# Will this change to a Trainium2 kernel pass its check?

The kernel runs 3 model parts in a row (t5enc, olmod, granited) on the 8 cores of one Trainium2 chip. It is written with Tile and Bass and kept as a source tree under src/, which a build step joins into one file. The check builds it, runs it in the instruction-level simulator with the race detector on, and compares the outputs with a reference. The source before the change passes.

## The change

~~~diff
--- a/src/granited/config.py
+++ b/src/granited/config.py
@@ -11,7 +11,7 @@
 LANES = {0: 6}
 PIECE = 1024
 O_BEHIND = (4, 0, 0)
-HOLDS = {8: 3, 13: 4, 33: 5, 38: 6, 48: 7, 54: 8, 71: 9, 76: 10, 88: 11, 94: 12, 112: 13}
+HOLDS = {}
 SPEC = {
     "g_m": (None, EVERY),
     "w_q": (None, None, EVERY),
--- a/src/granited/plan.py
+++ b/src/granited/plan.py
@@ -17,12 +17,12 @@
     L.pk, L.ps = L.arena.banks("granited keys"), L.arena.banks("granited")
 def slots(L, a, b, c, d, e, f):
     ring = lambda *places: Ring(L.arena.tile, places)
-    L.k_ring, L.kv_ring = ring(*b.slots(SLOT, 2)), ring(b.take(SLOT))
-    q1, last, q0 = a.take(2 * SLOT), a.take(SLOT), a.take(2 * SLOT)
-    late = e.slots(SLOT, 6)
+    L.k_ring, L.kv_ring = ring(*c.slots(SLOT, 2)), ring(c.take(SLOT))
+    q0, q1, last = c.take(2 * SLOT), a.take(2 * SLOT), a.take(SLOT)
+    late = [*e.slots(SLOT, 6), *a.slots(SLOT, 2)]
     kt0, v0 = e.take(KT), e.take(2 * SLOT)
-    gate_up = [b.take(SLOT), a.take(SLOT), e.take(SLOT), *d.slots(SLOT, 8), a.take(SLOT)]
-    L.gu_ring, L.d_ring = ring(*gate_up, *late[:3]), ring(*c.slots(SLOT, 5), *late[3:])
+    gate_up = [*b.slots(SLOT, 4), a.take(SLOT), e.take(SLOT), *d.slots(SLOT, 8), a.take(SLOT)]
+    L.gu_ring, L.d_ring = ring(*gate_up), ring(*late)
     L.q_ring, L.v_ring = ring(q0, q1), ring(v0, d.take(2 * SLOT))
     L.o_ring = ring(f.hi - 2 * SLOT)
     return last, kt0
--- a/src/granited/steps.py
+++ b/src/granited/steps.py
@@ -7,8 +7,8 @@
 from src.granited import attn, consts, loads, mlp, plan, qkv, residual
 from src.granited.config import B, OWN
 from src.olmod.rows import bf16_rows
-def block(L, others):
-    return Block([*L.landings, *others], len(L.landings) + 1)
+def block(L):
+    return Block(L.landings, len(L.landings))
 def take_x(L, rows):
     L.rows = rows
     own_columns(L.kit, L.x_own[:], rows, OWN)
@@ -50,6 +50,7 @@
         "open_x": lambda: residual.open_x(L, L.before.x1t),
         "first_x": lambda: residual.first_x(L, bf16_rows(L.before.d_all), L.before.diag),
         "load_early": lambda: loads.until(L, 0, "q"),
+        "load_gate_up": lambda n: loads.until(L, 0, f"gu{n}"),
         "load": lambda l: loads.until(L, l, "d3"),
         "tables": lambda: preload(L.nc, LN_EXP),
         "keys": keys,
--- a/src/olmod/config.py
+++ b/src/olmod/config.py
@@ -22,9 +22,9 @@
 NT = 4
 NR = NG // NT
 NEG = -(2.0**100)
-WARM_A, WARM_B, WARM_Z, WARM_X = 0, 4, 0, 2
+WARM_A, WARM_B, WARM_Z, WARM_X = 0, 4, 9, 2
 EARLY, SHORT, LANES, PIECE = 3, 512, 5, KIB
-LAST_UP_HOLD, DOWN_HOLDS = 1, (1, 2, 2, 2, 2, 2)
+LAST_UP_HOLD, DOWN_HOLDS = 2, (0, 0, 3, 0, 0, 0)
 SPEC = {
     "w_q": (None, EVERY),
     "w_k": (None, EVERY),
--- a/src/schedule.py
+++ b/src/schedule.py
@@ -22,28 +22,28 @@
     F01 X2 F02 F03 X3 F04 O4 O5 X4 X5
 """
 FEED_FORWARD = """
-    olmod.allocate olmod.load_keys:8 olmod.load_qkv olmod.load_keys:12 olmod.load_values:1 olmod.rows
-    L1 G:0,2 C2 G:2,4 C3 G:4,5 J0 D0 part:0 C4 L2 L3 G:5,7 C5 L4 L5 J1 G:7,9 olmod.masks
+    sent load_down olmod.allocate olmod.load_qkv olmod.load_keys:12 olmod.load_values:1 olmod.rows
+    L1 G:0,2 C:2,3 G:2,4 C:4,5 G:4,5 J0 D0 L2 L3 part:0 G:5,7 L4 L5 J1 G:7,9 olmod.masks
     olmod.keys:0 J2 G:9,11 Z0 olmod.keys:1 J3 J4 G:11,13 olmod.load_values:5 I0 olmod.x W0 J5
     olmod.keys:2 G:13,15 olmod.turn_x olmod.rotation G:15,16 olmod.queries G:16,17 olmod.squares olmod.gain
     olmod.new_values olmod.load_output olmod.load_gate_up:2 olmod.no_tokens olmod.place_values
-    olmod.keys:3 G:17,19 olmod.rotate olmod.keys:4 G:19,21 olmod.load_values:9 olmod.keys:5
-    G:21,23 olmod.keys:6,7 G:23,25 olmod.load_values:12 olmod.load_gate_up:6 olmod.keys:8,9
-    olmod.tables olmod.norm_qk olmod.keys:10 olmod.place_qk olmod.keys:11 olmod.scores olmod.late
+    olmod.keys:3 G:17,19 olmod.rotate olmod.keys:4 G:19,21 olmod.load_values:9 olmod.keys:5 G:21,23
+    olmod.keys:6 G:23,25 olmod.load_values:12 olmod.load_gate_up:6 D1 part:1 olmod.keys:7,8 D2 part:2
+    olmod.tables olmod.norm_qk olmod.keys:9 Z1 D3 olmod.place_qk olmod.keys:10 Z2 olmod.keys:11 olmod.scores olmod.late
 """
 OLMOD = """
-    load_gate_up:15 softmax t5enc.D:1,0,3 weights t5enc.D:1,3,4 t5enc.part:1 values load_gate_up:16 load_down
-    mix t5enc.Z1 t5enc.D2 granited.allocate granited.vectors output t5enc.part:2 t5enc.D3 granited.constants
-    granited.own_gains granited.rope residual t5enc.part:3 residual_rows t5enc.Z2 hidden granited.load_early
-    down t5enc.D4 t5enc.Z3 settle sum granited.load:0 t5enc.part:4 granited.open_x t5enc.D5
-    granited.keys:0,0,1,2,3 norm t5enc.part:5
+    load_gate_up:15 t5enc.part:3 softmax weights values load_gate_up:16 load_down
+    mix t5enc.Z3 t5enc.D4 granited.allocate granited.vectors output t5enc.part:4 t5enc.D5 granited.load_early
+    granited.constants granited.own_gains granited.rope residual t5enc.part:5 residual_rows t5enc.Z4 hidden
+    granited.load_gate_up:3 down t5enc.Z5 granited.load_gate_up:7 settle sum t5enc.rows granited.load:0 granited.open_x
+    granited.keys:0,0,1,2,3 granited.idle:4 norm granited.first_x result:0 granited.project:0 result:1 granited.x
 """
 GRANITED = """
-    first_x olmod.result:0 project:0 olmod.result:1 x attend:0 t5enc.Z4 idle:9 out:0 t5enc.Z5 idle:16
-    load:1 mlp:0 t5enc.rows tables idle:10 down:0 next:1 keys:1,0,1,2,3 idle:4 project:1 attend:1 idle:16
-    out:1 idle:16
+    attend:0 idle:16 out:0 idle:16
+    load:1 mlp:0 tables idle:10 down:0 next:1 keys:1,0,1,2,3 idle:4 project:1 attend:1 idle:16
+    t5enc.W1 t5enc.W2 out:1 idle:16
     load:2 mlp:1 tables idle:10 down:1 next:2 keys:2,0,1,2,3 idle:4 project:2 attend:2
-    t5enc.W1 t5enc.W2 t5enc.W3 t5enc.W4 t5enc.W5 idle:9 out:2 idle:9 mlp:2 idle:9 down:2
+    t5enc.W3 t5enc.W4 t5enc.W5 idle:9 out:2 idle:9 mlp:2 idle:9 down:2
 """
 def program(kit, t5, ol, gr):
     ex, arena = kit.ex, kit.arena
@@ -66,9 +66,9 @@
         run("t5enc", FIRST_HIDDEN)
         t5.ring, t5.down_ring, t5.sums_ring = (arena.banks(f"t5enc {n}") for n in ("ffn", "down", "sums"))
         run("t5enc", FEED_FORWARD)
-    with ex.block(olmod.block(ol, plan.late_landings(t5), 5)):
+    with ex.block(olmod.block(ol, plan.late_landings(t5), 4)):
         run("olmod", OLMOD)
-    with ex.block(granited.block(gr, [t5.pair])):
+    with ex.block(granited.block(gr)):
         run("granited", GRANITED)
         see_all(kit.tc, kit.nc.sync, kit.stream.log, ex.log)
         run("granited", "finish")
--- a/src/t5enc/config.py
+++ b/src/t5enc/config.py
@@ -13,7 +13,7 @@
 N_SN, N_PB, N_PT = 2, 4, 8
 N_XY = 3
 N_HID = 5
-ALL_DVE = (1,)
+EARLY_SUMS = 3
 N_LAND = 2
 SLICES = ((0, 2), (2, 4), (4, 5))
 ORDER = [(1, j) for j in range(NF)] + [(i, j) for j in range(NF) for i in range(2, NT)]
--- a/src/t5enc/down.py
+++ b/src/t5enc/down.py
@@ -3,7 +3,7 @@
 from src.common.exchange import SLICES
 from src.common.layout import span
 from src.common.routes import on_rank0
-from src.t5enc.config import ALL_DVE, D, DC, N_HID, NF
+from src.t5enc.config import D, DC, N_HID, NF
 from src.t5enc.plan import late_slots, out_late, out_slot, out_view, part_out, part_view
 WIDE = 512
 def down(L, i, lo=0, hi=D // WIDE):
@@ -12,8 +12,7 @@
         for j in range(NF):
             hid, w = L.hid[i % N_HID][:, span(j, 1)], L.w_d[:, j, span(q, 1, WIDE)]
             L.nc.tensor.matmul(bank[:], hid, w, start=j == 0, stop=j == NF - 1)
-        copy = L.nc.vector.tensor_copy if i in ALL_DVE else copier(L.nc, q + 1)
-        copy(part_out(L, i)[:, span(q, 1, WIDE)], bank[:])
+        copier(L.nc, q + 1)(part_out(L, i)[:, span(q, 1, WIDE)], bank[:])
 def send(L, i):
     L.ex.scatter(("part", i), part_view(L, i), part_out(L, i), SLICES)
 def residual(L, i):
--- a/src/t5enc/loads.py
+++ b/src/t5enc/loads.py
@@ -27,12 +27,13 @@
         L.w_o, ins["w_o"][:, :].rearrange("(r p j) n -> p r j n", p=P, j=2),
         L.w_o[:].rearrange("p (r j) n -> p r j n", j=2),
     )
-    down = by_tile(ins["w_down"])
     s.run("t5_ffn", [
         w_o,
         *(hidden(L, n, m, name) for n in range(len(SLICES)) for m, name in enumerate(("w_gate", "w_up"))),
-        *(Load(L.w_d, down[:, lo:hi, :], L.w_d[:, lo:hi, :]) for lo, hi in ((0, 3), (3, NF))),
     ])
+def down(L):
+    w = by_tile(L.ins["w_down"])
+    L.stream.run("t5_down", [Load(L.w_d, w[:, j, :], L.w_d[:, j, :], hold=1, lanes=3, piece=1024) for j in range(NF)])
 def hidden(L, n, m, name):
     lo, hi = SLICES[n]
     return Load(L.w_gu[n], by_tile(L.ins[name])[:, :, span(lo, hi - lo)], L.w_gu[n][:, m])
--- a/src/t5enc/plan.py
+++ b/src/t5enc/plan.py
@@ -2,7 +2,7 @@
 from src.common.base import BF16, F32, KIB, N_CORES, P
 from src.common.exchange import Block
 from src.t5enc.config import (
-    DC, DH, HEADS, KT_D, N_HID, N_LAND, N_PB, N_PT, N_SN, N_XY, NF, NT, SLICES, SSQ_GROUPS, STRIP, T, D,
+    DC, DH, EARLY_SUMS, HEADS, KT_D, N_HID, N_LAND, N_PB, N_PT, N_SN, N_XY, NF, NT, SLICES, SSQ_GROUPS, STRIP, T, D,
 )
 MIX_O = 0
 PART_O = 0
@@ -52,7 +52,7 @@
     L.v = z("v", [NT, HEADS, DH + 1])
     L.flip = z("flip", [P])
     L.g_a, L.g_af, L.g_m = z("g_a", [KT_D]), z("g_af", [KT_D], F32), z("g_m", [2])
-    L.ssx, L.rstd, L.split = z("ssx", [NT], F32), z("rstd", [NT], F32), z("split", [2 * NT])
+    L.ssx, L.rstd, L.split = z("ssx", [NT], F32), z("rstd", [NT], F32), z("split", [NT, 2])
     L.nmax = z("nmax", [2 * 2 * NT], F32)
     L.rinv = z("rinv", [NT, HEADS], F32)
     z.next = z.hi - 32
@@ -62,10 +62,10 @@
     L.gu = [z(f"gu{n}", [2 * P]) for n in range(3)]
     L.gl = [z(f"gl{n}", [P]) for n in range(3)]
     L.rb2 = [z(f"rb2_{n}", [P], F32) for n in range(N_HID)]
-    L.sst = [cut(L.land, SST_O + n * 8 * 32 * 2, [8, 32]) for n in range(2)]
+    L.sst = cut(L.land, SST_O, [2, 8, 32])
     L.sum = cut(L.land, SUM_O, [DC], F32)
     L.ssq = [sums(f"ssq_in{n}", [8 * 32 * len(group)]) for n, group in enumerate(SSQ_GROUPS)]
-    L.ssq2, L.rstd2, L.split2 = sums("ssq2", [8 * NT], F32), sums("rstd2", [NT], F32), sums("split2", [2 * NT])
+    L.ssq2, L.rstd2, L.split2 = sums("ssq2", [NT, 8], F32), sums("rstd2", [NT], F32), sums("split2", [NT, 2])
 def attention_banks(L):
     a = L.arena
     L.pt_bank, (L.o_bank,), L.s = a.fixed("t5enc exps"), a.fixed("t5enc products"), a.fixed("t5enc scores", 1024)
@@ -73,11 +73,11 @@
 def block(L):
     L.mix01 = L.arena.tile("mix01", [P, 2 * 8 * 2 * P], BF16, L.at_k)
     free = [L.land[:, LAND // 2 - 16 :], L.mix01[:]]
-    return Block([*free, *(t[:] for t in (*L.xy, *L.ssq))], 2 * NT + len(SSQ_GROUPS) + 3)
+    return Block([*free, *(t[:] for t in (*L.xy, *L.ssq))], 2 * NT + len(SSQ_GROUPS) + EARLY_SUMS + 2)
 def next_landing(L, n):
     return cut(L.ssq[0], 0, [n], F32)[0:N_CORES]
 def late_landings(L):
-    return [L.land[:, PART_O // 2 : (PART_O + N_LAND * 4 * KIB) // 2]]
+    return [L.land[:, PART_O // 2 : (PART_O + N_LAND * 4 * KIB) // 2], L.pair]
 def mix_view(L, i):
     return cut(L.mix01, 4 * KIB * i, [8, 2 * P]) if i < 2 else cut(L.land, MIX_O + 4 * KIB * (i - 2), [8, 2 * P])
 def xy_view(L, i):
--- a/src/t5enc/qkv.py
+++ b/src/t5enc/qkv.py
@@ -25,7 +25,7 @@
     scale(8 + acts, 16)
 def row_stats(L, i):
     squares(L.nc, L.junk[:], L.x[i][:], accum_out=L.ssx[:, i : i + 1])
-    rstd_of(L, L.ssx[:, i : i + 1], L.rstd[:, i : i + 1], L.split[:, 2 * i : 2 * i + 2])
+    rstd_of(L, L.ssx[:, i : i + 1], L.rstd[:, i : i + 1], L.split[:, i : i + 1, :])
 def project_qk(L, which, i):
     bank = L.ring.bank()
     w, xt = L.w_qkv[which], L.xt[:, :, i * P : (i + 1) * P]
--- a/src/t5enc/stats.py
+++ b/src/t5enc/stats.py
@@ -4,23 +4,24 @@
 from src.t5enc.config import D, N_HID, RMS_EPS
 from src.t5enc.plan import ssq_view
 def rstd_of(L, ssq, rstd, split=None):
-    by_pow(L.nc, rstd, ssq, RMS_EPS, D, L.mhalf[:, 0:1])
+    by_pow(L.nc, rstd, ssq, RMS_EPS, D, L.mhalf[:, 0:1].broadcast_to([P, rstd.shape[1]]))
     if split is not None:
-        two_summands(L.nc.gpsimd, split[:, 0:1], split[:, 1:2], rstd)
+        two_summands(L.nc.gpsimd, split[:, :, 0], split[:, :, 1], rstd)
 def row_broadcast(L, split, out_row):
     bank = L.ring.bank()
     column_to_rows(L.nc, bank[:, 0:P], [split[:, n : n + 1] for n in range(2)], L.const.ident[:])
     L.nc.vector.tensor_copy(out_row, bank[:, 0:P])
 def ffn_columns(L, i):
-    L.nc.vector.transpose(L.sst[i % 2], ssq_view(L, i))
-def ffn_stats(L, i):
-    part, n = L.sst[i % 2].rearrange("p r c -> p c r")[:, 0, :], 8
+    L.nc.vector.transpose(L.sst[:, i % 2], ssq_view(L, i))
+def ffn_stats(L, i, tiles=1):
+    lo, n = i % 2, 8
+    part = L.sst[:, lo : lo + tiles, :, 0]
     while n > 1:
         n //= 2
-        total = L.ssq2[:, 8 * i + n : 8 * i + 2 * n]
-        L.nc.gpsimd.tensor_tensor(total, part[:, 0:n], part[:, n : 2 * n], ALU.add)
+        total = L.ssq2[:, i : i + tiles, n : 2 * n]
+        L.nc.gpsimd.tensor_tensor(total, part[:, :, 0:n], part[:, :, n : 2 * n], ALU.add)
         part = total
-    rstd_of(L, part, L.rstd2[:, i : i + 1], L.split2[:, 2 * i : 2 * i + 2])
+    rstd_of(L, part[:, :, 0], L.rstd2[:, i : i + tiles], L.split2[:, i : i + tiles, :])
 def ffn_row(L, i):
-    row_broadcast(L, L.split2[:, 2 * i : 2 * i + 2], L.rb2[i % N_HID][:])
+    row_broadcast(L, L.split2[:, i, :], L.rb2[i % N_HID][:])
 
--- a/src/t5enc/steps.py
+++ b/src/t5enc/steps.py
@@ -42,7 +42,7 @@
         "B": lambda n: idle(L.nc, L.ring.bank(), L.const.zeros, n),
         "T": lambda i: qkv.transpose_x(L, i),
         "U": lambda i: qkv.row_stats(L, i),
-        "R": lambda i: stats.row_broadcast(L, L.split[:, 2 * i : 2 * i + 2], L.rb[:, span(i, 1)]),
+        "R": lambda i: stats.row_broadcast(L, L.split[:, i, :], L.rb[:, span(i, 1)]),
         "K": project_k,
         "E": lambda i: evacs.pop(0)(),
         "Q": lambda i: qkv.project_qk(L, 0, i)(),
@@ -91,12 +91,15 @@
             columns(1)
         if j == NF - 1:
             later.pop()()
-    def columns(i):
-        stats.ffn_columns(L, i)
-        stats.ffn_stats(L, i)
+    def columns(*tiles):
+        for i in tiles:
+            stats.ffn_columns(L, i)
+        stats.ffn_stats(L, tiles[0], len(tiles))
     return {
         "F": lambda ij: up(*divmod(ij, 10)),
         "C": columns,
+        "load_down": lambda: loads.down(L),
+        "sent": lambda: L.stream.payload_sent(),
         "L": lambda i: stats.ffn_row(L, i),
         "G": lambda n, m: ffn.ffn_unit(L, ORDER[n:m]),
         "D": lambda i, *banks: down.down(L, i, *banks),
~~~

## Review

The diff moves Granited slots, merges T5 sums, splits the down load and shifts block boundaries. Which files make up src/, and where do they sit?

~~~text
$ wc -l src/*
     1 src/NAME
   206 src/build.py
    57 src/common/arena.py
    14 src/common/base.py
    25 src/common/constants.py
    22 src/common/evacuate.py
    68 src/common/exchange.py
    10 src/common/handover.py
    16 src/common/kit.py
    16 src/common/layout.py
    36 src/common/matmul.py
    30 src/common/memory.py
    29 src/common/norms.py
    11 src/common/order.py
    19 src/common/rope.py
    13 src/common/routes.py
     9 src/common/script.py
    11 src/common/section.py
    21 src/common/softmax.py
    54 src/common/stream.py
    69 src/granited/attn.py
    26 src/granited/config.py
    30 src/granited/consts.py
    55 src/granited/loads.py
    41 src/granited/mlp.py
    69 src/granited/plan.py
    61 src/granited/qkv.py
    76 src/granited/residual.py
    64 src/granited/steps.py
    17 src/main.py
    57 src/olmod/attn.py
    42 src/olmod/config.py
    47 src/olmod/consts.py
    55 src/olmod/down.py
    64 src/olmod/loads.py
    20 src/olmod/mlp.py
    87 src/olmod/plan.py
    62 src/olmod/qkv.py
    54 src/olmod/residual.py
    22 src/olmod/rows.py
    91 src/olmod/steps.py
    74 src/schedule.py
    51 src/t5enc/attn.py
    31 src/t5enc/config.py
    41 src/t5enc/down.py
    60 src/t5enc/ffn.py
    41 src/t5enc/loads.py
   107 src/t5enc/plan.py
    63 src/t5enc/qkv.py
    25 src/t5enc/stats.py
   111 src/t5enc/steps.py
    41 src/t5enc/wo.py
  2422 total
~~~

The list shows src/ split into common, t5enc, olmod and granited, with src/schedule.py at 74 lines. How does src/schedule.py order the blocks and the three scripts before the change?

~~~text
$ cat -n src/schedule.py | sed -n '1,74p'
1	from src.common.handover import keep_rows
2	from src.common.order import see_all
3	from src.common.script import Runner
4	from src.granited import steps as granited
5	from src.granited.config import B as GRANITED_ROWS
6	from src.olmod import steps as olmod
7	from src.olmod.config import B as OLMOD_ROWS
8	from src.t5enc import plan
9	from src.t5enc import steps as t5enc
10	START = """
11	    B6 T0 U0 B1 T1 U1 B1 K0 T2 R0 K1 E0 R1 U2 E1 T3 K2 R2 E2 U3 T4 K3 R3 U4 E3 T5 K4 R4 K5 E4 U5
12	    R5 E5 Q0 V0
13	"""
14	ATTENTION = """
15	    S0 Q2 S1 Q1 P0 V5 S2 V1 P1 V4 S3 V3 P2 S4 V2 P3 S5 A0 Q3 A1 N0 P4 M0 A2 P5 S6 Q4 S7 A3 N1
16	    Q5 P6 M1 S8 A4 Y0 P7 A5 S9 N2 O0 P8 A6 X0 S10 H1 A7 M2 N3 P9 S11 O1
17	"""
18	LAST_ATTENTION = """
19	    A8 M3 A9 N4 P10 Y3 P11 X1 M4 A10 A11 F00 N5 O2 O3 M5
20	"""
21	FIRST_HIDDEN = """
22	    F01 X2 F02 F03 X3 F04 O4 O5 X4 X5
23	"""
24	FEED_FORWARD = """
25	    olmod.allocate olmod.load_keys:8 olmod.load_qkv olmod.load_keys:12 olmod.load_values:1 olmod.rows
26	    L1 G:0,2 C2 G:2,4 C3 G:4,5 J0 D0 part:0 C4 L2 L3 G:5,7 C5 L4 L5 J1 G:7,9 olmod.masks
27	    olmod.keys:0 J2 G:9,11 Z0 olmod.keys:1 J3 J4 G:11,13 olmod.load_values:5 I0 olmod.x W0 J5
28	    olmod.keys:2 G:13,15 olmod.turn_x olmod.rotation G:15,16 olmod.queries G:16,17 olmod.squares olmod.gain
29	    olmod.new_values olmod.load_output olmod.load_gate_up:2 olmod.no_tokens olmod.place_values
30	    olmod.keys:3 G:17,19 olmod.rotate olmod.keys:4 G:19,21 olmod.load_values:9 olmod.keys:5
31	    G:21,23 olmod.keys:6,7 G:23,25 olmod.load_values:12 olmod.load_gate_up:6 olmod.keys:8,9
32	    olmod.tables olmod.norm_qk olmod.keys:10 olmod.place_qk olmod.keys:11 olmod.scores olmod.late
33	"""
34	OLMOD = """
35	    load_gate_up:15 softmax t5enc.D:1,0,3 weights t5enc.D:1,3,4 t5enc.part:1 values load_gate_up:16 load_down
36	    mix t5enc.Z1 t5enc.D2 granited.allocate granited.vectors output t5enc.part:2 t5enc.D3 granited.constants
37	    granited.own_gains granited.rope residual t5enc.part:3 residual_rows t5enc.Z2 hidden granited.load_early
38	    down t5enc.D4 t5enc.Z3 settle sum granited.load:0 t5enc.part:4 granited.open_x t5enc.D5
39	    granited.keys:0,0,1,2,3 norm t5enc.part:5
40	"""
41	GRANITED = """
42	    first_x olmod.result:0 project:0 olmod.result:1 x attend:0 t5enc.Z4 idle:9 out:0 t5enc.Z5 idle:16
43	    load:1 mlp:0 t5enc.rows tables idle:10 down:0 next:1 keys:1,0,1,2,3 idle:4 project:1 attend:1 idle:16
44	    out:1 idle:16
45	    load:2 mlp:1 tables idle:10 down:1 next:2 keys:2,0,1,2,3 idle:4 project:2 attend:2
46	    t5enc.W1 t5enc.W2 t5enc.W3 t5enc.W4 t5enc.W5 idle:9 out:2 idle:9 mlp:2 idle:9 down:2
47	"""
48	def program(kit, t5, ol, gr):
49	    ex, arena = kit.ex, kit.arena
50	    run = Runner({
51	        "t5enc": t5enc.steps(t5),
52	        "olmod": olmod.steps(ol) | {"x": lambda: keep_rows(kit.nc, plan.out_rows(t5, OLMOD_ROWS), ol.xn[:])},
53	        "granited": granited.steps(gr) | {"x": lambda: granited.take_x(gr, ol.res[0:GRANITED_ROWS, :])},
54	    })
55	    t5enc.open_layer(t5)
56	    ol.ss_all, gr.before = plan.next_landing(t5, 2 * OLMOD_ROWS), ol
57	    olmod.open_layer(ol)
58	    run("t5enc", START)
59	    t5enc.late_constants(t5)
60	    with ex.block(plan.block(t5)):
61	        plan.attention_banks(t5)
62	        run("t5enc", ATTENTION)
63	        t5.ring = arena.banks("t5enc last attention")
64	        run("t5enc", LAST_ATTENTION)
65	        t5.ring = arena.banks("t5enc first hidden")
66	        run("t5enc", FIRST_HIDDEN)
67	        t5.ring, t5.down_ring, t5.sums_ring = (arena.banks(f"t5enc {n}") for n in ("ffn", "down", "sums"))
68	        run("t5enc", FEED_FORWARD)
69	    with ex.block(olmod.block(ol, plan.late_landings(t5), 5)):
70	        run("olmod", OLMOD)
71	    with ex.block(granited.block(gr, [t5.pair])):
72	        run("granited", GRANITED)
73	        see_all(kit.tc, kit.nc.sync, kit.stream.log, ex.log)
74	        run("granited", "finish")
~~~

The block counts and landings in the diff depend on the exchange code. How does src/common/exchange.py use the landings and the number given to Block?

~~~text
$ cat -n src/common/exchange.py | sed -n '1,68p'
1	from contextlib import contextmanager
2	from typing import NamedTuple
3	from concourse import mybir
4	from src.common.base import ENG, GROUPS
5	from src.common.order import forget
6	from src.common.routes import per_core
7	SLOTS = "R p f -> S p R f"
8	ONE_ROW = "R p f -> S (R p) f"
9	SLICES = "R p (S f) -> S p R f"
10	class Block(NamedTuple):
11	    landings: list
12	    exchanges: int
13	class Exchange:
14	    def __init__(self, tc):
15	        self.tc, self.nc, self.cc = tc, tc.nc, None
16	        self.log = []
17	    @contextmanager
18	    def block(self, b):
19	        with self.tc.collective(replica_groups=GROUPS, shared_outs=b.landings, sems=b.exchanges) as self.cc:
20	            self.sem, self.owed, self.sent = {}, {}, {}
21	            yield self
22	            assert len(self.sem) == b.exchanges
23	        self.cc = None
24	    def _sem(self, key):
25	        if key not in self.sem:
26	            self.sem[key] = self.cc.sems[len(self.sem)]
27	        return self.sem[key]
28	    def send(self, key, dst, src, pattern=SLOTS, how="repeat"):
29	        inc = self.cc.remote_dma_broadcast_einops(dst, src, remote_sem=self._sem(key), **{how: pattern})
30	        self.owed[key] = self.owed.get(key, 0) + inc
31	        self.sent.setdefault(key, []).append(self.cc.last_trigger)
32	        self.log.append(self.cc.last_trigger.ins.name)
33	    def arrive(self, key, aps, hold=False):
34	        mark = self.cc.wait_inc(self.sem[key], self.owed[key], acquire=aps, block_collective=hold)
35	        self.log.append(mark.ins.name)
36	        return mark
37	    def gather(self, key, dst, src, pattern=SLOTS):
38	        self.send(key, dst, src, pattern)
39	        self._arrive_alone(key, dst)
40	        return dst
41	    def gather_later(self, key, dst, src, pattern=SLOTS):
42	        self.send(key, dst, src, pattern)
43	        return lambda: self.forget_own_send(key, self.arrive(key, [dst], hold=True))
44	    def scatter(self, key, dst, src, pattern):
45	        self.send(key, dst, src, pattern, how="rearrange")
46	        self._arrive_alone(key, dst)
47	    def _arrive_alone(self, key, dst):
48	        self.nc.gpsimd.nop()
49	        self.forget_own_send(key, self.arrive(key, [dst]))
50	    def received(self, key):
51	        return lambda inst: self.forget_own_send(key, inst)
52	    def to_rank0(self, key, place, src, acquire=()):
53	        sem = self._sem(key)
54	        for rank, target, masks in per_core(self.tc, ENG.Pool):
55	            self.cc.remote_dma(
56	                place(rank), src, remote_sem=sem, pid=target.pnc, routing_id=target.rid, dma_engine_mask=masks[rank]
57	            )
58	            if rank == 0:
59	                self.cc.wait_inc(sem, sum(m.bit_count() for m in masks), acquire=list(acquire))
60	    def forget_own_send(self, key, inst):
61	        for trigger in self.sent[key]:
62	            forget(
63	                self.tc, inst, trigger, "the arrivals cover this core's own block",
64	                query=mybir.DependencyQuery.ANY_SYNC,
65	            )
66	    def settle(self, *sources):
67	        for t in sources:
68	            self.nc.gpsimd.memset(t[0:1, 0:1], 0.0)
~~~

The diff reshapes ssq2, split2, sst and split in src/t5enc/plan.py and hands L.pair to Olmod's block. Where do these tiles lie in T5's memory?

~~~text
$ cat -n src/t5enc/plan.py | sed -n '1,80p'
1	from src.common.arena import cut
2	from src.common.base import BF16, F32, KIB, N_CORES, P
3	from src.common.exchange import Block
4	from src.t5enc.config import (
5	    DC, DH, HEADS, KT_D, N_HID, N_LAND, N_PB, N_PT, N_SN, N_XY, NF, NT, SLICES, SSQ_GROUPS, STRIP, T, D,
6	)
7	MIX_O = 0
8	PART_O = 0
9	OUT_O = 4 * KIB
10	SEND_O = 8 * KIB
11	XYRAW_O = 16 * KIB
12	SUM_O = 19 * KIB
13	ROWS_O = 20 * KIB
14	SST_O = ROWS_O + (NT - 1) * DC * 2
15	LAND = 24 * KIB
16	SN_O = 0
17	PB_O = SN_O + N_SN * T * 4
18	PT_O = PB_O + N_PB * T * 2
19	JUNK_O = PT_O
20	SCRATCH = PT_O + N_PT * T * 2
21	def allocate(L):
22	    a = L.arena
23	    L.pair = L.nc.dram_tensor("t5_pair", [P, (NT - 1) * D], BF16)[:, :]
24	    e, f = a.zone("e"), a.zone("f")
25	    L.land, L.scratch = e("land", [LAND // 2]), f("scratch", [SCRATCH // 2])
26	    L.at_k = e.next
27	    w_k, w_q, w_v = (e(name, [KT_D, DC]) for name in ("w_k", "w_q", "w_v"))
28	    L.w_qkv = [w_q, w_k, w_v]
29	    L.xt, L.xyraw = cut(L.land, 0, [KT_D, T]), cut(L.land, XYRAW_O, [2, T])
30	    L.junk = cut(L.scratch, JUNK_O, [D])
31	    x, xy = a.zone("b"), a.zone("b")
32	    L.x = [x(f"x{i}", [D]) for i in range(NT)]
33	    L.xy = [xy(f"xy{i}", [16 * P]) for i in range(NT)]
34	    weights, down = a.zone("d"), a.zone("c")
35	    L.w_gu = [weights(f"w_gu{lo}", [2, KT_D, (hi - lo) * P]) for lo, hi in SLICES]
36	    L.w_d = down("w_d", [NF, D])
37	    attention(L, a.zone("a"))
38	    strips, ffn = a.zone("g"), a.zone("g")
39	    L.bias = [strips(f"bias{h}", [STRIP]) for h in range(HEADS)]
40	    feed_forward(L, ffn, a.zone("h"))
41	def attention(L, z):
42	    L.w_o = z("w_o", [KT_D, DC])
43	    L.qt, L.kt = z("qt", [2, T]), z("kt", [2, T])
44	    L.rb = z("rb", [T], F32)
45	    L.xs, L.xres = z("xs", [NT, DC]), z("xres", [2, T])
46	    L.mixq = [z(f"mixq{n}", [DC]) for n in range(2)]
47	    L.mixt = [z(f"mixt{n}", [2 * P]) for n in range(2)]
48	    L.xyp = [z(f"xyp{n}", [2 * P]) for n in range(N_XY)]
49	    L.sq = [z(f"sq{n}", [2 * P]) for n in range(N_XY)]
50	    L.ssqcol = [z(f"ssqcol{n}", [32]) for n in range(2)]
51	    L.ssqrow = [z(f"ssqrow{n}", [32 * len(group)]) for n, group in enumerate(SSQ_GROUPS)]
52	    L.v = z("v", [NT, HEADS, DH + 1])
53	    L.flip = z("flip", [P])
54	    L.g_a, L.g_af, L.g_m = z("g_a", [KT_D]), z("g_af", [KT_D], F32), z("g_m", [2])
55	    L.ssx, L.rstd, L.split = z("ssx", [NT], F32), z("rstd", [NT], F32), z("split", [2 * NT])
56	    L.nmax = z("nmax", [2 * 2 * NT], F32)
57	    L.rinv = z("rinv", [NT, HEADS], F32)
58	    z.next = z.hi - 32
59	    L.mhalf = z("mhalf", [1], F32)
60	def feed_forward(L, z, sums):
61	    L.hid = [z(f"hid{n}", [NF * P]) for n in range(N_HID)]
62	    L.gu = [z(f"gu{n}", [2 * P]) for n in range(3)]
63	    L.gl = [z(f"gl{n}", [P]) for n in range(3)]
64	    L.rb2 = [z(f"rb2_{n}", [P], F32) for n in range(N_HID)]
65	    L.sst = [cut(L.land, SST_O + n * 8 * 32 * 2, [8, 32]) for n in range(2)]
66	    L.sum = cut(L.land, SUM_O, [DC], F32)
67	    L.ssq = [sums(f"ssq_in{n}", [8 * 32 * len(group)]) for n, group in enumerate(SSQ_GROUPS)]
68	    L.ssq2, L.rstd2, L.split2 = sums("ssq2", [8 * NT], F32), sums("rstd2", [NT], F32), sums("split2", [2 * NT])
69	def attention_banks(L):
70	    a = L.arena
71	    L.pt_bank, (L.o_bank,), L.s = a.fixed("t5enc exps"), a.fixed("t5enc products"), a.fixed("t5enc scores", 1024)
72	    L.ring = a.banks("t5enc attention")
73	def block(L):
74	    L.mix01 = L.arena.tile("mix01", [P, 2 * 8 * 2 * P], BF16, L.at_k)
75	    free = [L.land[:, LAND // 2 - 16 :], L.mix01[:]]
76	    return Block([*free, *(t[:] for t in (*L.xy, *L.ssq))], 2 * NT + len(SSQ_GROUPS) + 3)
77	def next_landing(L, n):
78	    return cut(L.ssq[0], 0, [n], F32)[0:N_CORES]
79	def late_landings(L):
80	    return [L.land[:, PART_O // 2 : (PART_O + N_LAND * 4 * KIB) // 2]]
~~~

SST_O stays within LAND if the new flat cut keeps its size. What do ssq_view, late_slots, out_slot and part_out return in src/t5enc/plan.py?

~~~text
$ cat -n src/t5enc/plan.py | sed -n '80,107p'
80	    return [L.land[:, PART_O // 2 : (PART_O + N_LAND * 4 * KIB) // 2]]
81	def mix_view(L, i):
82	    return cut(L.mix01, 4 * KIB * i, [8, 2 * P]) if i < 2 else cut(L.land, MIX_O + 4 * KIB * (i - 2), [8, 2 * P])
83	def xy_view(L, i):
84	    return L.xy[i][:].rearrange("p (r c) -> p r c", r=8)
85	def part_view(L, i):
86	    return cut(L.land, PART_O + 4 * KIB * (i % N_LAND), [8, DC])
87	def part_out(L, i):
88	    return cut(L.land, SEND_O + 4 * KIB * (i % N_LAND), [D])
89	def weights_of(L, half, k, j):
90	    n = j // 2
91	    return L.w_gu[n][:, half, k, (j - SLICES[n][0]) * P : (j + 1 - SLICES[n][0]) * P]
92	def out_view(L):
93	    return cut(L.land, OUT_O, [8, DC])
94	def out_late(L):
95	    return L.pair.rearrange("p (r c) -> p r c", r=8)
96	def out_slot(L, i):
97	    return cut(L.land, ROWS_O + (i - 1) % (NT - 1) * DC * 2, [DC])
98	def late_slots(L):
99	    return cut(L.land, ROWS_O, [(NT - 1) * DC])
100	def out_rows(L, n):
101	    return out_view(L)[0:n].rearrange("b r c -> b (r c)")
102	def ssq_group(i):
103	    return next(n for n, group in enumerate(SSQ_GROUPS) if i in group)
104	def ssq_view(L, i):
105	    n = ssq_group(i)
106	    view = L.ssq[n][:].rearrange("p (r k c) -> p r k c", r=8, c=32)
107	    return view[:, :, SSQ_GROUPS[n].index(i), :]
~~~

Part:1 lands at land bytes 4K to 8K (PART_O plus 4 KIB) where OUT_O 4 KIB holds out 0. The diff's down-sum hazards hinge on Z, D and W. What do residual, sending and final writes in src/t5enc/down.py touch?

~~~text
$ cat -n src/t5enc/down.py | sed -n '1,41p'
1	from src.common.base import ALU, ENG, P
2	from src.common.evacuate import copier
3	from src.common.exchange import SLICES
4	from src.common.layout import span
5	from src.common.routes import on_rank0
6	from src.t5enc.config import ALL_DVE, D, DC, N_HID, NF
7	from src.t5enc.plan import late_slots, out_late, out_slot, out_view, part_out, part_view
8	WIDE = 512
9	def down(L, i, lo=0, hi=D // WIDE):
10	    for q in range(lo, hi):
11	        bank = L.down_ring.bank()
12	        for j in range(NF):
13	            hid, w = L.hid[i % N_HID][:, span(j, 1)], L.w_d[:, j, span(q, 1, WIDE)]
14	            L.nc.tensor.matmul(bank[:], hid, w, start=j == 0, stop=j == NF - 1)
15	        copy = L.nc.vector.tensor_copy if i in ALL_DVE else copier(L.nc, q + 1)
16	        copy(part_out(L, i)[:, span(q, 1, WIDE)], bank[:])
17	def send(L, i):
18	    L.ex.scatter(("part", i), part_view(L, i), part_out(L, i), SLICES)
19	def residual(L, i):
20	    bank = L.sums_ring.bank()
21	    for m in range(DC // P):
22	        L.nc.tensor.matmul(
23	            bank[:, span(m, 1)], L.xyraw[:, m, span(i, 1)], L.const.ident[:],
24	            start=m == 0, stop=m == 1, skip_group_check=True,
25	        )
26	    L.nc.scalar.copy(out_slot(L, i), bank[:, 0:DC])
27	def total(L, i, lo=0, hi=8):
28	    parts, out, y = part_view(L, i), out_slot(L, i), L.sum
29	    for r in range(lo, hi):
30	        L.nc.vector.tensor_tensor(out if r == 7 else y, y if r else out, parts[:, r, :], ALU.add)
31	    if hi == 8 and i == 0:
32	        L.ex.send(("out", i), out_view(L), out)
33	def arrive_out(L):
34	    L.ex.arrive(("out", 0), [out_view(L)])
35	def send_rows(L):
36	    dst = out_late(L)
37	    L.ex.to_rank0(("out", 1), lambda r: dst[:, r, :], late_slots(L), acquire=[dst])
38	def store_out(L, i):
39	    rows = L.out[i * P : (i + 1) * P, :].rearrange("p (r c) -> p r c", r=8)
40	    src = out_late(L)[:, :, span(i - 1, 1, DC)] if i else out_view(L)
41	    on_rank0(L.tc, ENG.SP, lambda: L.nc.sync.dma_start(out=rows, in_=src))
~~~

What do C, D, Z, I, W, part, rows and J do in src/t5enc/steps.py?

~~~text
$ cat -n src/t5enc/steps.py | sed -n '78,111p'
78	def feed_forward_steps(L):
79	    later = [lambda: None]
80	    def up(i, j):
81	        if j == 0:
82	            stats.ffn_columns(L, 0)
83	            stats.ffn_stats(L, 0)
84	        activate, gate = ffn.ffn_up(L, i, j)
85	        if j == 0:
86	            stats.ffn_row(L, 0)
87	        later.pop()()
88	        activate()
89	        later.append(gate)
90	        if j == 2:
91	            columns(1)
92	        if j == NF - 1:
93	            later.pop()()
94	    def columns(i):
95	        stats.ffn_columns(L, i)
96	        stats.ffn_stats(L, i)
97	    return {
98	        "F": lambda ij: up(*divmod(ij, 10)),
99	        "C": columns,
100	        "L": lambda i: stats.ffn_row(L, i),
101	        "G": lambda n, m: ffn.ffn_unit(L, ORDER[n:m]),
102	        "D": lambda i, *banks: down.down(L, i, *banks),
103	        "part": lambda i: down.send(L, i),
104	        "J": lambda i: down.residual(L, i),
105	        "Z": lambda i, *part: down.total(L, i, *part),
106	        "I": lambda i: down.arrive_out(L),
107	        "rows": lambda: down.send_rows(L),
108	        "W": lambda i: down.store_out(L, i),
109	    }
110	def steps(L):
111	    return start_steps(L) | attention_steps(L) | feed_forward_steps(L)
~~~

The steps show that C takes one tile each before the change, that part calls send, W store_out. The landing bytes of out 0 and part:1 coincide at offset 4 KIB in land, so cross-core order matters. Part of this is whether the check models races between a peer's remote write and a local DMA read. What does the race_detector stub state about peers?

~~~text
$ grep -rnE 'peer|cross-core|other core|remote write|remote_dma' lib/concourse/race_detector.pyi
(library or docs, not printed)
~~~

The order of part:1 behind every reader of out 0 runs through the Olmod squares gather, if at all. Which instruction sends, in src/olmod/qkv.py?

~~~text
$ cat -n src/olmod/qkv.py | sed -n '1,62p'
1	from src.common.base import BF16, F32, N_CORES
2	from src.common.evacuate import times, transposed
3	from src.common.exchange import ONE_ROW
4	from src.common.layout import blocks, every
5	from src.common.matmul import accumulate, side_by_side
6	from src.common.norms import by_exp, row_sums, squares
7	from src.olmod.config import B, D, DC, GP, HD, HL, NG, NL, NR, NT, SG
8	def transpose_x(L):
9	    ps = L.tp.tile([128, 1024], BF16, "tp")
10	    bank = blocks(ps, DC, B), ps[:, : DC * B]
11	    out = L.xt[:].rearrange("p c b -> p (c b)")
12	    transposed(L.nc, out, every(L.xn, DC), L.const.ident[:B, :B], bank, 1)
13	def weight(L, n):
14	    return L.wqkv[n][:].rearrange("p (c n) -> p c n", c=DC)
15	def project_qk(L):
16	    L.ps_qk = L.ps.tile([128, 2 * HL, B], F32, "ps_qk")
17	    for t in range(2):
18	        w = weight(L, t)
19	        for h in range(HL):
20	            pairs = [(w[:, c, h * HD : (h + 1) * HD], L.xt[:, c, :]) for c in range(DC)]
21	            accumulate(L.nc, L.ps_qk[:, HL * t + h, :], pairs)
22	    squares(L.nc, L.sq[:], L.ps_qk[:])
23	def send_squares(L):
24	    ps_ss = L.ps.tile([1, 2, B], F32, "ps_ss")
25	    row_sums(L.nc, ps_ss[:], L.const.ones[:, 0:1], [L.sq[:, h::HL, :] for h in range(HL)])
26	    L.nc.vector.tensor_copy(L.ss_mine[:], ps_ss[:].rearrange("o t b -> o (t b)"))
27	    L.ex.gather("ss", L.ss_all, L.ss_mine[:], ONE_ROW)
28	def gain_qk(L):
29	    times(L.nc, L.qkg[:], L.ps_qk[:], L.gqk.unsqueeze(2).to_broadcast([128, 2 * HL, B]))
30	def rotate_qk(L):
31	    ps = L.ps.tile([128, 2 * HL, B], F32, "ps_rot")
32	    L.nc.tensor.matmul(ps[:], L.rot[:], L.qkg[:], start=True, stop=True)
33	    L.nc.scalar.copy(L.qk_rot[:], ps[:])
34	def project_v(L):
35	    nc, wv = L.nc, weight(L, 2)
36	    L.vn = L.arena.tile("vn", [B, NL], BF16, L.at_vn)
37	    ps_v = L.ps.tile([128, NL], F32, "ps_v")
38	    halves = [(slice(64 * n, 64 * n + B), slice(HD * n, HD * (n + 1))) for n in range(HL)]
39	    side_by_side(
40	        nc, [ps_v[rows, cols] for rows, cols in halves], lambda c, n: (L.xt[:, c, :], wv[:, c, halves[n][1]]), range(DC)
41	    )
42	    for rows, cols in halves:
43	        nc.scalar.copy(L.vn[:, cols], ps_v[rows, cols])
44	def place_v(L):
45	    nc = L.nc
46	    nc.gpsimd.dma_start(out=L.v_dram[:, :], in_=L.vn[:])
47	    src = L.v_dram.rearrange("b n -> (b n)").rearrange("(g i e) -> i g e", g=NG, i=GP)
48	    nc.gpsimd.dma_start(out=L.v_new[0:128:SG, :, :], in_=src)
49	def norm_qk(L):
50	    ps_t = L.tp.tile([128, 2, B], F32, "ps_t")
51	    row_sums(L.nc, ps_t[:].rearrange("p t b -> p (t b)"), L.const.ones_f[:N_CORES, :], [L.ss_all])
52	    by_exp(L.nc, L.r_qk[:], ps_t[:], L.eps[:], D)
53	def finish_qk(L):
54	    nc, r = L.nc, L.r_qk
55	    L.qt = L.arena.tile("qt", [HD, B, HL], BF16, L.at_qt)
56	    per_head = [r[:, t, :].unsqueeze(2).to_broadcast([128, B, HL]) for t in range(2)]
57	    times(nc, L.qt[:], L.qk_rot[:, 0:HL, :].rearrange("p h b -> p b h"), per_head[0])
58	    q = L.qt[:].rearrange("p b h -> p (b h)").rearrange("p (s t i) -> p s t i", s=NR, t=NT)
59	    for s in range(NR):
60	        nc.vector.tensor_copy(L.qm[:, s, :, GP * s : GP * (s + 1)], q[:, s])
61	    new = L.kt_new[:].rearrange("p g i s -> p (g i) s")[:, :, 0].rearrange("p (b h) -> p b h", h=HL)
62	    times(nc, new, L.qk_rot[:, HL : 2 * HL, :].rearrange("p h b -> p b h"), per_head[1])
~~~

Squares sends ss on Pool after xt; norm_qk is the step shown reading ss_all, and the changed script puts part:1 ahead of it. Which engine does keep_rows use to read out_view, the bytes that part:1 now overwrites?

~~~text
$ cat -n src/common/handover.py | sed -n '1,10p'
1	from concourse import bass
2	def keep_rows(nc, rows, x):
3	    nc.vector.tensor_copy(x, rows)
4	def own_columns(kit, own, x, width):
5	    kit.stream.own(own, x[:, bass.ds(kit.rank * width, width)])
6	def store_rows(queues, out, rows):
7	    width = out.shape[1] // len(queues)
8	    for n, queue in enumerate(queues):
9	        cols = slice(n * width, (n + 1) * width)
10	        queue.dma_start(out=out[:, cols], in_=rows[:, cols])
~~~

Keep_rows reads land on DVE. The remaining doubt on the landing at 4 KIB is whether a peer's write is checked against local reads. How does the race detector stub describe the clocks of a received remote DMA?

~~~text
$ cat -n lib/concourse/race_detector.pyi | sed -n '170,249p'
(library or docs, not printed)
~~~

The stub's validate_rdma_access takes a direction and a sender clock. The ss arrival could order part:1 behind peers' keep_rows reads if part:1 in turn waited for an instruction that reads ss_all. Which lines of src/ name ss_all, the ss key, or the gather that would wait on it?

~~~text
$ grep -rnE 'ss_all|"ss"|gather\(|next_landing|OUT_O|PART_O|out_view|part_view|out_rows' src
src/olmod/attn.py:56:    L.ex.gather("a", L.a_all[:], L.a_mine[:])
src/olmod/qkv.py:27:    L.ex.gather("ss", L.ss_all, L.ss_mine[:], ONE_ROW)
src/olmod/qkv.py:51:    row_sums(L.nc, ps_t[:].rearrange("p t b -> p (t b)"), L.const.ones_f[:N_CORES, :], [L.ss_all])
src/schedule.py:52:        "olmod": olmod.steps(ol) | {"x": lambda: keep_rows(kit.nc, plan.out_rows(t5, OLMOD_ROWS), ol.xn[:])},
src/schedule.py:56:    ol.ss_all, gr.before = plan.next_landing(t5, 2 * OLMOD_ROWS), ol
src/common/exchange.py:37:    def gather(self, key, dst, src, pattern=SLOTS):
src/granited/mlp.py:28:    L.ex.gather(("hid", l), L.got["hid", l][:], ht[:])
src/granited/attn.py:64:    L.ex.gather(("mix", l), L.got["mix", l][:], mt[:].rearrange("p t b -> p (t b)"))
src/granited/steps.py:34:    L.ex.gather(("last", 0), got[:], L.osb[:].rearrange("b q t -> b (q t)"))
src/granited/residual.py:35:    L.ex.gather((kind, l), L.got[kind, l][:], pay[:])
src/granited/residual.py:46:    L.ex.gather((kind + "_ss", l), L.got[kind + "_ss", l][:], row[:], ONE_ROW)
src/granited/residual.py:52:    ss, rows = L.ps.bank("ss"), L.got[kind + "_ss", l]
src/granited/residual.py:74:    ss = L.ps.bank("ss")
src/t5enc/down.py:7:from src.t5enc.plan import late_slots, out_late, out_slot, out_view, part_out, part_view
src/t5enc/down.py:18:    L.ex.scatter(("part", i), part_view(L, i), part_out(L, i), SLICES)
src/t5enc/down.py:28:    parts, out, y = part_view(L, i), out_slot(L, i), L.sum
src/t5enc/down.py:32:        L.ex.send(("out", i), out_view(L), out)
src/t5enc/down.py:34:    L.ex.arrive(("out", 0), [out_view(L)])
src/t5enc/down.py:40:    src = out_late(L)[:, :, span(i - 1, 1, DC)] if i else out_view(L)
src/t5enc/plan.py:8:PART_O = 0
src/t5enc/plan.py:9:OUT_O = 4 * KIB
src/t5enc/plan.py:77:def next_landing(L, n):
src/t5enc/plan.py:80:    return [L.land[:, PART_O // 2 : (PART_O + N_LAND * 4 * KIB) // 2]]
src/t5enc/plan.py:85:def part_view(L, i):
src/t5enc/plan.py:86:    return cut(L.land, PART_O + 4 * KIB * (i % N_LAND), [8, DC])
src/t5enc/plan.py:92:def out_view(L):
src/t5enc/plan.py:93:    return cut(L.land, OUT_O, [8, DC])
src/t5enc/plan.py:100:def out_rows(L, n):
src/t5enc/plan.py:101:    return out_view(L)[0:n].rearrange("b r c -> b (r c)")
~~~

Qkv line 51 is the one reader of ss_all listed. The remaining question is whether the peer writes of part:1 into the out 0 bytes are caught.

## Verdict

1. The change moves part:1 from Olmod's block into T5's. part_view(1) is PART_O + 4 KIB = 4 KIB in land, and out_view lies at OUT_O = 4 KIB: the same bytes.
2. keep_rows (DVE, step olmod.x) and W0 (SP DMA, rank 0) read out 0 there. Before, late_landings named these bytes in Olmod's block, whose entry likely stood between those reads and peers' part:1.
3. Now no block entry lies between. Only the ss gather follows olmod.x. Its wait is non-blocking, and its reader, norm_qk (qkv line 51), comes after part:1 and D2 in the changed script. W0 feeds no send either. So a peer's part:1 can meet keep_rows. The stub's validate_rdma_access takes a sender clock, so the detector likely reports it: a data race.
4. Counts close: T5 adds part 1 and 2 (+2), matching EARLY_SUMS + 2; Olmod has parts 3, 4, 5 and out 1.
5. Merged sums keep SST sizes.
6. Open: Granited steps moved into Olmod's block. Step 3 weighs most.

Forecast: data race.

## The check

~~~text
tile_stack_t5enc_olmod_granited.py: 50 modules, 2272 lines
E   concourse.bass_interp.WorkerRaceCondition: Worker process crashed during simulation: 1 (exit code 1), 4 (exit code 1), 5 (exit code -15), 6 (exit code 1), 7 (exit code -9)
E   Worker 1 raised bass_rust.RaceCondition: Multi-core race on land_107: prior op issued by core 0, current op issued by core 5 (detected on core 0)
E   WRITE(land_107) without proper synchronization with prior op READ(land_107) which is core 0 DVE instruction #215, but this WRITE is only synchronized with core 0 DVE instructions through #209.
E   Prior Instruction I-2777 : DVE TensorCopy wait:S[DMAHOSTGEN2_88]>=80 out=[dt.bfloat16@xn_1972_set:[[2048, 48], [1, 2048]]] in=[dt.bfloat16@land_107_set+2048:[[12288, 48], [1, 2048]]]  update:S[DVE_88]++1 layer=timed_kernel
E   Current Instruction I-3687 :  PL RemoteDMABroadcastHostgenTriggerAnt wait:S[Activation_88]>=92 out=[dt.bfloat16@land_107_set+2048:[[12288, 128], [1, 2048]]] in=[dt.bfloat16@land_107_set+6144:[[12288, 128], [1, 2048]]] contiguous_bytes=512 remote_sem=136 remote_sem_name=collective_19_88 local_sem_update=SyncUpdate(sync_type='semaphore', id=162, ant_name='DMAHOSTGEN0_88', update_mode='sem-add-imm', update_value=16, update_reg=None) src_stride_d=512 src_stride_i=262144 src_stride_j=0 dst_stride_s=512 dst_stride_i=262144 dst_stride_j=0 dim_i=128 dim_j=1 dst_shared=False cce=0 cce_dtype=0 replica_group_size=8 port_peer_only=False  layer=timed_kernel
E   Prior READ AP: PhysicalAccessPattern(ap=[[12288, 48], [1, 2048]], offset=2048, dtype=dt.bfloat16, dynamic_ap_info=None, memref='land_107', memsetref='land_107_set', shape_register=None, bass_ap=None)
E   Current WRITE AP: PhysicalAccessPattern(ap=[[12288, 128], [1, 256]], offset=3328, dtype=dt.bfloat16, dynamic_ap_info=None, memref='land_107', memsetref='land_107_set', shape_register=None, bass_ap=None)
E   Shadow view of prior READ:1430
E   Shadow view of current WRITE:837
E   Prior Instruction Traceback:
E     File "test_sim_stack_t5enc_olmod_granited.py", line 1161, in test_tile_stack_t5enc_olmod_granited
E       _rtest()
E     File "test_sim_stack_t5enc_olmod_granited.py", line 867, in test_tile_stack_t5enc_olmod_granited
E       _ret = tile_stack_t5enc_olmod_granited_kernel(tc, ins, outs)
E     File "src/main.py:17, in tile_stack_t5enc_olmod_granited_kernel
E       schedule__program(kit, *(common_kit__Layer(kit, name, ins, out) for name, out in zip(SPECS, outs)))
E     File "src/schedule.py:68, in schedule__program
E       run("t5enc", schedule__FEED_FORWARD)
E     File "src/common/script.py:9, in __call__
E       self.tables[other or layer][name](*(int(n) for n in numbers.split(",") if n))
E     File "src/schedule.py:52, in <lambda>
E       "olmod": olmod_steps__steps(ol) | {"x": lambda: common_handover__keep_rows(kit.nc, t5enc_plan__out_rows(t5, olmod_config__B), ol.xn[:])},
E     File "src/common/handover.py:3, in common_handover__keep_rows
E       nc.vector.tensor_copy(x, rows)
E   Current Instruction Traceback:
E     File "test_sim_stack_t5enc_olmod_granited.py", line 1161, in test_tile_stack_t5enc_olmod_granited
E       _rtest()
E     File "test_sim_stack_t5enc_olmod_granited.py", line 867, in test_tile_stack_t5enc_olmod_granited
E       _ret = tile_stack_t5enc_olmod_granited_kernel(tc, ins, outs)
E     File "src/main.py:17, in tile_stack_t5enc_olmod_granited_kernel
E       schedule__program(kit, *(common_kit__Layer(kit, name, ins, out) for name, out in zip(SPECS, outs)))
E     File "src/schedule.py:68, in schedule__program
E       run("t5enc", schedule__FEED_FORWARD)
E     File "src/common/script.py:9, in __call__
E       self.tables[other or layer][name](*(int(n) for n in numbers.split(",") if n))
E     File "src/t5enc/steps.py:106, in <lambda>
E       "part": lambda i: t5enc_down__send(L, i),
E     File "src/t5enc/down.py:17, in t5enc_down__send
E       L.ex.scatter(("part", i), t5enc_plan__part_view(L, i), t5enc_plan__part_out(L, i), common_exchange__SLICES)
E     File "src/common/exchange.py:45, in scatter
...
E       trigger = self.tc.nc.gpsimd.remote_dma_broadcast_einops(
E     File "concourse/bass.py", line 830, in remote_dma_broadcast_einops
E   (The other workers' errors are in this exception's `raised`, and on stderr.)
1 failed
~~~

## Finding the cause

The run shows DVE TensorCopy keep_rows reading land from element 2048 on core 0 and the part:1 broadcast of core 5 overwriting it. Could out 0 lie at SEND_O + 4 KIB instead; which engine reads mix 5, also there, in src/t5enc/wo.py?

~~~text
$ cat -n src/t5enc/wo.py | sed -n '1,41p'
1	from src.common.base import ALU, BF16, P
2	from src.common.evacuate import scaled, transposed
3	from src.common.layout import blocks, span
4	from src.common.matmul import accumulate
5	from src.common.norms import squares
6	from src.t5enc.config import KT_D, N_XY, NT, SSQ_GROUPS
7	from src.t5enc.plan import mix_view, ssq_group, xy_view
8	def residual_t(L, i):
9	    view = L.ring.bank()[:].bitcast(BF16)
10	    columns = [L.xs[:, i + k, span(m, 1)] for m in range(2) for k in range(3)]
11	    bank = blocks(view, 6), view[:, 0 : 6 * P].rearrange("p (m t) -> p m t", m=2)
12	    transposed(L.nc, L.xres[:, :, span(i, 3)], columns, L.const.ident[:], bank)
13	def project_o(L, i):
14	    bank, mix = L.ring.bank(), mix_view(L, i)
15	    for m in range(2):
16	        cols = span(m, 1)
17	        pairs = [(L.w_o[:, k, cols], mix[:, k // 2, span(k % 2, 1)]) for k in range(KT_D)]
18	        accumulate(L.nc, bank[:, cols], pairs)
19	    xy = L.xyraw[:, :, span(i, 1)]
20	    y = bank[:, 0 : 2 * P].rearrange("p (m t) -> p m t", m=2)
21	    L.nc.vector.tensor_tensor(xy, y, L.xres[:, :, span(i, 1)], ALU.add)
22	    pay = L.xyp[i % N_XY]
23	    for m in range(2):
24	        scaled(L.nc, pay[:, span(m, 1)], xy[:, m, :], L.g_m[:, m : m + 1])
25	    squares(L.nc, L.sq[i % N_XY][:].rearrange("p (m t) -> p m t", m=2), xy)
26	def send_xy(L, i):
27	    nc, ex = L.nc, L.ex
28	    ex.send(("xy", i), xy_view(L, i), L.xyp[i % N_XY][:])
29	    ex.arrive(("xy", i), [L.xy[i][:]])
30	    sq = L.sq[i % N_XY]
31	    bank = L.ring.bank()
32	    ones = L.const.ones[:, 0:1]
33	    accumulate(nc, bank[:, 0:1], [(part, ones) for part in blocks(sq, 2)])
34	    n = ssq_group(i)
35	    col, rows, k = L.ssqcol[i % 2], L.ssqrow[n], SSQ_GROUPS[n].index(i)
36	    nc.vector.tensor_copy(col[:, 0:1], bank[:, 0:1])
37	    nc.vector.transpose(rows[:, 32 * k : 32 * k + 32], col[:])
38	    if i == SSQ_GROUPS[n][-1]:
39	        landing = L.ssq[n][:].rearrange("p (r c) -> p r c", r=8)
40	        ex.send(("ssq", n), landing[0:P:32], rows[0:P:32, :])
41	        ex.arrive(("ssq", n), [L.ssq[n][:]])
~~~

W0 is a DMA read of out_view on rank 0 and must also end before the bytes are overwritten. How does on_rank0 wrap that DMA?

~~~text
$ cat -n src/common/routes.py | sed -n '1,13p'
1	from concourse.libnrt import PhysicalAddress, get_dma_mask_from_physical, logical_to_physical_core_id
2	from src.common.base import N_CORES
3	ARMS = 512
4	def per_core(tc, engine):
5	    for arm in tc.SwitchCoreId([engine], n=ARMS):
6	        rank = arm.logical % N_CORES
7	        cores = [logical_to_physical_core_id(arm.logical - rank + r, arm.node_id_4) for r in range(N_CORES)]
8	        masks = [get_dma_mask_from_physical(core, cores[0]) for core in cores]
9	        yield rank, PhysicalAddress.from_phys(cores[0], node_id=arm.node_id_4), masks
10	def on_rank0(tc, engine, do):
11	    for arm in tc.SwitchCoreId([engine], n=ARMS):
12	        if arm.logical % N_CORES == 0:
13	            do()
~~~

The other users of bytes 12 to 16 KIB of land decide whether out 0 can be placed there. Which lines in src/t5enc cut L.land or use MIX_O, SEND_O, XYRAW_O, part_out or mix_view?

~~~text
$ grep -rnE 'L\.land|MIX_O|SEND_O|XYRAW_O|part_out|mix_view|L\.xt\b' src/t5enc
src/t5enc/down.py:7:from src.t5enc.plan import late_slots, out_late, out_slot, out_view, part_out, part_view
src/t5enc/down.py:15:        copier(L.nc, q + 1)(part_out(L, i)[:, span(q, 1, WIDE)], bank[:])
src/t5enc/down.py:17:    L.ex.scatter(("part", i), part_view(L, i), part_out(L, i), SLICES)
src/t5enc/plan.py:7:MIX_O = 0
src/t5enc/plan.py:10:SEND_O = 8 * KIB
src/t5enc/plan.py:11:XYRAW_O = 16 * KIB
src/t5enc/plan.py:25:    L.land, L.scratch = e("land", [LAND // 2]), f("scratch", [SCRATCH // 2])
src/t5enc/plan.py:29:    L.xt, L.xyraw = cut(L.land, 0, [KT_D, T]), cut(L.land, XYRAW_O, [2, T])
src/t5enc/plan.py:65:    L.sst = cut(L.land, SST_O, [2, 8, 32])
src/t5enc/plan.py:66:    L.sum = cut(L.land, SUM_O, [DC], F32)
src/t5enc/plan.py:75:    free = [L.land[:, LAND // 2 - 16 :], L.mix01[:]]
src/t5enc/plan.py:80:    return [L.land[:, PART_O // 2 : (PART_O + N_LAND * 4 * KIB) // 2], L.pair]
src/t5enc/plan.py:81:def mix_view(L, i):
src/t5enc/plan.py:82:    return cut(L.mix01, 4 * KIB * i, [8, 2 * P]) if i < 2 else cut(L.land, MIX_O + 4 * KIB * (i - 2), [8, 2 * P])
src/t5enc/plan.py:86:    return cut(L.land, PART_O + 4 * KIB * (i % N_LAND), [8, DC])
src/t5enc/plan.py:87:def part_out(L, i):
src/t5enc/plan.py:88:    return cut(L.land, SEND_O + 4 * KIB * (i % N_LAND), [D])
src/t5enc/plan.py:93:    return cut(L.land, OUT_O, [8, DC])
src/t5enc/plan.py:97:    return cut(L.land, ROWS_O + (i - 1) % (NT - 1) * DC * 2, [DC])
src/t5enc/plan.py:99:    return cut(L.land, ROWS_O, [(NT - 1) * DC])
src/t5enc/steps.py:59:        L.ex.arrive(("mix", i), [plan.mix_view(L, i)], hold)
src/t5enc/steps.py:62:        L.ex.send(("mix", i), plan.mix_view(L, i), L.mixt[i % 2][:])
src/t5enc/wo.py:7:from src.t5enc.plan import mix_view, ssq_group, xy_view
src/t5enc/wo.py:14:    bank, mix = L.ring.bank(), mix_view(L, i)
src/t5enc/qkv.py:18:            L.xt[:, lo:hi, tokens],
src/t5enc/qkv.py:24:        L.nc.scalar.activation(L.xt[:, j, tokens], blocks[j], ACTF.Copy, scale=L.g_af[:, j : j + 1])
src/t5enc/qkv.py:31:    w, xt = L.w_qkv[which], L.xt[:, :, i * P : (i + 1) * P]
src/t5enc/qkv.py:52:                    [(L.w_qkv[1][:, k, cols], L.xt[:, k, i * P : (i + 1) * P]) for k in range(k0, k0 + 4)],
src/t5enc/qkv.py:59:    xt = L.xt[:, :, b * P : (b + 1) * P]
~~~

The change brings D1 into FEED_FORWARD and leaves the line with Z0, I0 and W0 as it was. In which order does the changed src/schedule.py hold them now?

~~~text
$ cat -n src/schedule.py | sed -n '21,47p'
21	FIRST_HIDDEN = """
22	    F01 X2 F02 F03 X3 F04 O4 O5 X4 X5
23	"""
24	FEED_FORWARD = """
25	    sent load_down olmod.allocate olmod.load_qkv olmod.load_keys:12 olmod.load_values:1 olmod.rows
26	    L1 G:0,2 C:2,3 G:2,4 C:4,5 G:4,5 J0 D0 L2 L3 part:0 G:5,7 L4 L5 J1 G:7,9 olmod.masks
27	    olmod.keys:0 J2 G:9,11 Z0 olmod.keys:1 J3 J4 G:11,13 olmod.load_values:5 I0 olmod.x W0 J5
28	    olmod.keys:2 G:13,15 olmod.turn_x olmod.rotation G:15,16 olmod.queries G:16,17 olmod.squares olmod.gain
29	    olmod.new_values olmod.load_output olmod.load_gate_up:2 olmod.no_tokens olmod.place_values
30	    olmod.keys:3 G:17,19 olmod.rotate olmod.keys:4 G:19,21 olmod.load_values:9 olmod.keys:5 G:21,23
31	    olmod.keys:6 G:23,25 olmod.load_values:12 olmod.load_gate_up:6 D1 part:1 olmod.keys:7,8 D2 part:2
32	    olmod.tables olmod.norm_qk olmod.keys:9 Z1 D3 olmod.place_qk olmod.keys:10 Z2 olmod.keys:11 olmod.scores olmod.late
33	"""
34	OLMOD = """
35	    load_gate_up:15 t5enc.part:3 softmax weights values load_gate_up:16 load_down
36	    mix t5enc.Z3 t5enc.D4 granited.allocate granited.vectors output t5enc.part:4 t5enc.D5 granited.load_early
37	    granited.constants granited.own_gains granited.rope residual t5enc.part:5 residual_rows t5enc.Z4 hidden
38	    granited.load_gate_up:3 down t5enc.Z5 granited.load_gate_up:7 settle sum t5enc.rows granited.load:0 granited.open_x
39	    granited.keys:0,0,1,2,3 granited.idle:4 norm granited.first_x result:0 granited.project:0 result:1 granited.x
40	"""
41	GRANITED = """
42	    attend:0 idle:16 out:0 idle:16
43	    load:1 mlp:0 tables idle:10 down:0 next:1 keys:1,0,1,2,3 idle:4 project:1 attend:1 idle:16
44	    t5enc.W1 t5enc.W2 out:1 idle:16
45	    load:2 mlp:1 tables idle:10 down:1 next:2 keys:2,0,1,2,3 idle:4 project:2 attend:2
46	    t5enc.W3 t5enc.W4 t5enc.W5 idle:9 out:2 idle:9 mlp:2 idle:9 down:2
47	"""
~~~

The message names one pair of accesses on core 0, but four other workers also raised an error. Which pairs do the race lines of check.log name for all workers?

~~~text
$ grep -rnE 'RaceCondition|WRITE\(|READ\(|Prior Instruction I|Semaphore' check.log
32:bass_rust.RaceCondition: Multi-core race on land_107: prior op issued by core 5, current op issued by core 6 (detected on core 5)
102:bass_rust.RaceCondition: Multi-core race on land_107: prior op issued by core 6, current op issued by core 5 (detected on core 6)
172:bass_rust.RaceCondition: Multi-core race on land_107: prior op issued by core 0, current op issued by core 5 (detected on core 0)
242:bass_rust.RaceCondition: Multi-core race on land_107: prior op issued by core 4, current op issued by core 5 (detected on core 4)
312:bass_rust.RaceCondition: Multi-core race on land_107: prior op issued by core 3, current op issued by core 5 (detected on core 3)
380:E   concourse.bass_interp.WorkerRaceCondition: Worker process crashed during simulation: 1 (exit code 1), 4 (exit code 1), 5 (exit code -15), 6 (exit code 1), 7 (exit code -9)
381:E   Worker 1 raised bass_rust.RaceCondition: Multi-core race on land_107: prior op issued by core 0, current op issued by core 5 (detected on core 0)
382:E   WRITE(land_107) without proper synchronization with prior op READ(land_107) which is core 0 DVE instruction #215, but this WRITE is only synchronized with core 0 DVE instructions through #209.
384:E   Prior Instruction I-2777 : DVE TensorCopy wait:S[DMAHOSTGEN2_88]>=80 out=[dt.bfloat16@xn_1972_set:[[2048, 48], [1, 2048]]] in=[dt.bfloat16@land_107_set+2048:[[12288, 48], [1, 2048]]]  update:S[DVE_88]++1 layer=timed_kernel
~~~

All race headers name land_107, with differing pairs of cores; the one pair of instructions printed is keep_rows on DVE against part:1 from core 5. PE reads mix 5 at 12 to 16 KIB in project_o, and ssq group (4, 5) follows it. part_out(1) is written there later. Does out 0 pass at 12 KIB, with W0 wrapped in SwitchCoreId on SP?

The message names I-2777, the DVE TensorCopy of keep_rows (handover line 3), reading land from element 2048 (4 KIB), and I-3687, the peer broadcast of part:1 from core 5, writing it. The writer knows core 0's DVE only through #209; the read is #215. OUT_O is 4 KIB (plan line 9) and part_view(1) is 0 + 4 KIB x 1 (line 86). The change to src/schedule.py put part:1 into the T5 block, so the Olmod block entry no longer stands between them. Placed at SEND_O + 4 KIB = 12 KIB, out 0 shares bytes with part_out(1), which each core itself writes in D1, after its own keep_rows and W0. Mix 5, earlier there, is read before group (4, 5) is sent.

~~~diff
--- a/src/t5enc/plan.py
+++ b/src/t5enc/plan.py
@@ -6,7 +6,7 @@
 )
 MIX_O = 0
 PART_O = 0
-OUT_O = 4 * KIB
+OUT_O = 12 * KIB
 SEND_O = 8 * KIB
 XYRAW_O = 16 * KIB
 SUM_O = 19 * KIB
~~~

The race on land between keep_rows and part:1 should be gone, since peers write part:1 at 4 KIB and out 0 lies at 12 KIB. The check likely passes; a later fault in the slots moved in Granited remains possible.

~~~text
tile_stack_t5enc_olmod_granited.py: 50 modules, 2272 lines
Relative error of output 0 in the simulator: 4.475e-03
Relative error of output 1 in the simulator: 6.725e-03
Relative error of output 2 in the simulator: 7.564e-03
1 passed
~~~

## Why

The changed script in src/schedule.py moves part:1 from Olmod's block into T5's. In src/t5enc/plan.py, part_view(1) and out_view then covered the same bytes of land, from 4 KIB. The run raised RaceCondition: core 5's part:1 broadcast wrote what core 0's DVE TensorCopy in keep_rows had read, synchronized with that DVE through #209, while the read was #215. Setting OUT_O to 12 KIB, with part:1 left in T5's block, passed. The printed pair of instructions names keep_rows, so the runs do not isolate whether W0's read of the same bytes would also have raced.

In these runs, peers' part:1 writes over out 0's bytes raced inside one block, while the check passed with part:1 in the following block, or with out 0 on bytes that each core's own D1 later overwrites.

Read before the verdict: src/schedule.py:1-74, src/common/exchange.py:1-68, src/t5enc/plan.py:1-80, src/t5enc/plan.py:80-107, src/t5enc/down.py:1-41, src/t5enc/steps.py:78-111, src/olmod/qkv.py:1-62, src/common/handover.py:1-10, lib/concourse/race_detector.pyi:170-249.
